# Will this change to a Trainium2 kernel pass its check?

The kernel runs 3 model parts in a row (tinystar, lstm, stablelm) on the 8 cores of one Trainium2 chip. It is written with Tile and Bass and kept as a source tree under src/, which a build step joins into one file. The check builds it, runs it in the instruction-level simulator with the race detector on, and compares the outputs with a reference. The source before the change passes.

## The change

~~~diff
--- a/src/duet.py
+++ b/src/duet.py
@@ -37,37 +37,43 @@
     def spread(self, s):
         n = heads.rotate(s, self.sl)
         heads.spread(s, self.arena, self.c, self.sl, n)
-    def warm(self, n):
-        return lambda s: cell.warm(s, self.arena, self.c, self.ls, n)
     def pieces(self):
         low, high = (0, 1), (2, 3)
         return (
-            (self.pump(1), self.second_drive, self.own_inputs(0), self.by_step(2), self.by_step(3), self.drive(1, low), self.turn(2), self.warm(4)),
-            (self.pump(1), self.own_inputs(1), self.drive(1, high), self.turn(4), self.warm(6)),
-            (self.pump(1), self.project(0), self.first_rows, self.by_step(4), self.turn(4), self.warm(6)),
-            (self.pump(1), self.by_step(5), self.own_inputs(2), self.drive(2, low), self.drive(2, high), self.statistics, self.turn(3), self.warm(4)),
-            (self.pump(1), self.turned, self.by_step(6), self.turn(4), self.warm(6)),
-            (self.pump(1), self.by_step(7), self.own_inputs(3), self.drive(3, low), self.drive(3, high), self.qkv(0), self.warm(4)),
-            (self.pump(1), self.qkv(1), self.project(1), self.turn(4), self.warm(4)),
-            (self.pump(1), self.spread, self.project(2), self.turn(4), self.warm(6)),
+            (self.pump(1), self.second_drive, self.own_inputs(0), self.by_step(2), self.by_step(3), self.drive(1, low), self.turn(1)),
+            (self.pump(1), self.own_inputs(1), self.drive(1, high), self.turn(3)),
+            (self.pump(1), self.project(0), self.first_rows, self.by_step(4), self.by_step(5), self.drive(2, low), self.turn(2)),
+            (self.pump(1), self.own_inputs(2), self.drive(2, high), self.statistics, self.by_step(6), self.by_step(7), self.turn(3)),
+            (self.pump(1), self.own_inputs(3), self.turned, self.drive(3, low), self.turn(2)),
+            (self.pump(1), self.drive(3, high), self.qkv(0)),
+            (self.pump(1), self.qkv(1), self.project(1), self.turn(1)),
+            (self.pump(1), self.qkv(2), self.project(2)),
         )
-    def run(self, x, send_outputs):
+    def sends(self):
+        ls, sl, gather = self.ls, self.sl, self.exchange.gather
+        inputs = lambda n: lambda: start.send_inputs(ls, self.exchange, n)
+        tokens = lambda n: lambda: self.outputs.tokens(self.exchange, ls, n)
+        rows = lambda i: lambda: self.outputs.rows(self.exchange, ls, i)
+        return ((inputs(4), inputs(5)), (inputs(6), inputs(7)), (lambda: gather(sl.x[:], ls.first[:]),), (tokens(0), tokens(1)),
+                (tokens(2), tokens(3), rows(0)), (tokens(4), tokens(5)), (tokens(6), tokens(7), rows(1)), (rows(2),))
+    def run(self, x, outputs):
+        self.outputs = outputs
         lanes, arena, c, ls, sl = self.lanes, self.arena, self.c, self.ls, self.sl
         start.turned(lanes, arena, c, ls, x, self.exchange)
         start.start_state(lanes, arena, c, ls)
         with Section(lanes, "wait") as s:
-            self.keys.turn(s, 4)
-        for n, pieces in enumerate(self.pieces()):
-            steps.run(lanes, arena, c, ls, n, self.exchange, pieces)
-            if n == 2:
-                self.exchange.gather(sl.x[:], ls.first[:])
+            self.keys.turn(s, 5)
+        for n, (pieces, sends) in enumerate(zip(self.pieces(), self.sends())):
+            steps.run(lanes, arena, c, ls, n, self.exchange, pieces, sends)
             if n == 3:
                 norm.power(lanes, c, sl)
         with Section(lanes, "last_rows") as s:
             self.stream.pump(s, len(self.stream.loads) - self.stream.sent)
             self.keys.turn(s, 32 - self.keys.next)
+            self.spread(s)
             self.project(3)(s)
-        send_outputs()
+        outputs.rows(self.exchange, ls, 3)
+        outputs.store(0)
         with Section(lanes, "decode") as s:
             d = attend.Decode(s, arena, c, sl)
             d.prepare()
--- a/src/lstm/cell.py
+++ b/src/lstm/cell.py
@@ -2,6 +2,10 @@
 from src.lstm.config import CELL, FORGET, FT, IN, KT, OUT, PER, PITCH, SEQS
 def gates_of(arena, i):
     return arena.bank(2 * (i % 2), 2)
+def fold(s, p):
+    both = p.w_in[:, 0:2, :]
+    s.dve.mark(s.lanes.nc.vector.tensor_tensor(both, both, p.w_in[:, FT:KT, :], Alu.add))
+    s.done(s.dve, p.w_in)
 def by_step(s, lane, p, i, t):
     src = p.xt[2 * i + t]
     view = src[:].rearrange("p r (f b) -> p f b r", f=FT)
@@ -14,8 +18,8 @@
     s.claim(s.pe, ("inputs", i), ("gates", i % 2))
     for q in quarters:
         out = gates[:, q * PITCH + steps[0] * SEQS:q * PITCH + (steps[-1] + 1) * SEQS]
-        for k in range(KT):
-            nc.tensor.matmul(out, lhsT=p.w_in[:, k, q * P:(q + 1) * P], rhs=p.xs[i][:, steps[0]:steps[-1] + 1, k % FT, :], start=i > 0 and q % 2 == 0 and k == 0, stop=False,
+        for k in range(FT):
+            nc.tensor.matmul(out, lhsT=p.w_in[:, k, q * P:(q + 1) * P], rhs=p.xs[i][:, steps[0]:steps[-1] + 1, k, :], start=i > 0 and q % 2 == 0 and k == 0, stop=False,
                              skip_group_check=True)
         last = nc.tensor.matmul(out, lhsT=p.b_in[:, q * P:(q + 1) * P], rhs=c.ones[:, 0:len(steps) * SEQS], start=False, stop=False,
                                 skip_group_check=True)
@@ -31,11 +35,6 @@
                 first = s.pe.mark(last)
     s.done(s.pe, p.w_back, arena.pairs[i % 2], at=s.pe.mark(last))
     return first, s.pe.n
-def warm(s, arena, c, p, n):
-    s.claim(s.pe, 7)
-    for _ in range(n):
-        last = s.lanes.nc.tensor.matmul(arena.bank(7), lhsT=c.ident[:], rhs=p.w_back[:, 0, :], start=True, stop=True)
-    s.done(s.pe, p.w_back, c.ident, arena.pairs[3], at=s.pe.mark(last))
 def advance(s, arena, p, i, t, ready):
     nc, gates = s.lanes.nc, gates_of(arena, i)
     view = gates.rearrange("p (q n) -> p q n", n=PITCH)[:, :, t * SEQS:(t + 1) * SEQS]
--- a/src/lstm/plan.py
+++ b/src/lstm/plan.py
@@ -15,7 +15,7 @@
         self.prod = act.take("ls_prod", [P, 2, SEQS], F32)
         self.xsend = act.take("ls_xsend", [P, STEPS, FT, PER], BF16)
         self.yt = act.take("ls_yt", [P, 2, SEQS], BF16)
-        self.y1 = act.take("ls_y1", [SEQS, STEPS, P], BF16)
+        self.y1 = [act.take(f"ls_y1{i}", [SEQS, 2, P], BF16) for i in range(4)]
         self.y0 = arena.region("act", skip=46080).take("y0", [P, FT * P], BF16)
         const = arena.region("const", skip=11 * 1024)
         self.w_own = const.take("ls_w_own", [P, KT, P], BF16)
--- a/src/lstm/project.py
+++ b/src/lstm/project.py
@@ -20,10 +20,10 @@
         last = nc.tensor.transpose(ps[:, t * P:(t + 1) * P], p.yt[:, t, :], c.ident[:])
     n = s.pe.mark(last)
     s.act.wait(s.pe, n)
-    s.give(bank, s.act, s.act.mark(nc.scalar.copy(p.y1[:, 2 * i:2 * i + 2, :].rearrange("p t u -> p (t u)"), ps)))
+    s.give(bank, s.act, s.act.mark(nc.scalar.copy(p.y1[i][:].rearrange("p t u -> p (t u)"), ps)))
     s.done(s.pe, p.w_own, p.state[i], p.yt, c.ident, arena.pairs[bank // 2])
     s.done(s.dve, p.yt, p.b_own, p.xown, arena.pairs[bank // 2])
-    s.done(s.act, p.y1, arena.pairs[bank // 2])
+    s.done(s.act, p.y1[i], arena.pairs[bank // 2])
 def first_rows(s, arena, c, p, bank):
     nc = s.lanes.nc
     ps = arena.bank16(bank)[:, 0:P]
--- a/src/lstm/start.py
+++ b/src/lstm/start.py
@@ -1,5 +1,6 @@
 from src.common.order import Section
 from src.common.types import P
+from src.lstm import cell
 from src.lstm.config import EARLY, FIRST_I, FT, KT, PER, SEQS
 def turned(lanes, arena, c, p, x, exchange):
     nc = lanes.nc
@@ -42,6 +43,7 @@
         s.act.wait(s.pe, n)
         s.act.mark(nc.scalar.copy(p.cell[0][:], ps[:, 0:SEQS]))
         s.act.mark(nc.scalar.copy(p.b_own[:], ps[:, SEQS:SEQS + 1]))
+        cell.fold(s, p)
         s.done(s.pe, *p.h0, p.c0, p.b_row, c.ident, arena.pairs[2])
         s.done(s.dve, p.h0t, arena.pairs[2])
         s.done(s.act, p.cell[0], p.b_own, arena.pairs[2])
--- a/src/lstm/steps.py
+++ b/src/lstm/steps.py
@@ -1,8 +1,6 @@
 from src.common.order import Section
 from src.lstm import cell
-from src.lstm.config import EARLY, STEPS
-from src.lstm.start import send_inputs
-def run(lanes, arena, c, p, n, exchange, pieces):
+def run(lanes, arena, c, p, n, exchange, pieces, after):
     i, t = divmod(n, 2)
     with Section(lanes, f"step{n}") as s:
         if n == 0:
@@ -22,6 +20,6 @@
         for piece in pieces:
             piece(s)
     exchange.gather(p.state[i][:, t], p.send[t][:])
-    if EARLY + n < STEPS:
-        send_inputs(p, exchange, EARLY + n)
+    for piece in after:
+        piece()
 
--- /dev/null
+++ b/src/outputs.py
@@ -0,0 +1,25 @@
+from src.common.types import BF16, P
+from src.lstm.config import SEQS, STEPS
+from src.tinystar.config import D
+PARTS = 8
+class Outputs:
+    def __init__(self, nc, outs):
+        self.nc, self.outs = nc, outs
+        self.y0 = nc.dram_tensor("y0all", [P, 8, D], BF16, addr_space="Shared")
+        self.y1 = [nc.dram_tensor(f"y1all{i}", [SEQS, 8, 2 * P], BF16, addr_space="Shared") for i in range(STEPS // 2)]
+    def buffers(self):
+        return [self.y0[:, :, :], *(t[:, :, :] for t in self.y1)]
+    def tokens(self, exchange, ls, n):
+        cols = slice(n * D // PARTS, (n + 1) * D // PARTS)
+        exchange.gather(self.y0[:, :, cols], ls.y0[:, cols])
+    def rows(self, exchange, ls, i):
+        exchange.gather(self.y1[i][:, :, :], ls.y1[i][:].rearrange("b t u -> b (t u)"))
+    def store(self, n):
+        if n == 0:
+            self.nc.sync.dma_start(out=self.outs[0].rearrange("(i c) d -> i c d", c=8), in_=self.y0[:, :, :])
+        for i, t in enumerate(self.y1):
+            for k in range(2):
+                first = (2 * i + k) * SEQS
+                rows = self.outs[1][first:first + SEQS, :].rearrange("b (r u) -> b r u", u=P)
+                self.nc.sync.dma_start(out=rows, in_=t[:, :, k * P:(k + 1) * P])
+
--- a/src/schedule.py
+++ b/src/schedule.py
@@ -3,40 +3,40 @@
 from src.common.exchange import Exchange
 from src.common.order import Lanes, Section
 from src.common.stream import Stream
-from src.common.types import BF16, P
 from src.duet import Duet
+from src.outputs import PARTS, Outputs
 from src.lstm import load as lstm_load
-from src.lstm.config import SEQS, STEPS
+from src.lstm.config import STEPS
 from src.lstm.plan import Plan as LstmPlan
 from src.stablelm import load as stablelm_load
 from src.stablelm.keys import Keys
 from src.stablelm.plan import Plan as StablelmPlan
 from src.tinystar import layers as tinystar
 from src.tinystar import load as tinystar_load
-from src.tinystar.config import D
 from src.tinystar.plan import Plan as TinystarPlan
-SENDS = 2 + STEPS + STEPS + 1 + 2 + 2 + 1
+SENDS = 2 + STEPS + STEPS + 1 + PARTS + STEPS // 2 + 2 + 1
 def all_loads(ins, c, ts, ls, sl):
     first, second = tinystar_load.loads(ins, ts, 0), tinystar_load.loads(ins, ts, 1)
-    keys = stablelm_load.cache(sl.keys, ins["stablelm_k_past"])
+    halves = stablelm_load.cache(sl.keys, ins["stablelm_k_past"], 2)
+    keys = [halves[i:i + 2] for i in range(0, len(halves), 2)]
     values = stablelm_load.cache(sl.values, ins["stablelm_v_past"], 2)
     w_q, w_k, w_v, w_o = stablelm_load.weights(ins, sl)
     slots = ts.slots.tensors
     w_back, w_in, h0a, h0b, c0, *rest = lstm_load.loads(ins, c, ls)
     start = [w_v.over(slots[6]), w_in.over(slots[0]), w_back.over(slots[1]), h0a.over(slots[0]), h0b.over(slots[1]), c0.over(slots[6]), *rest]
     wkv, w_q1, w_o1 = second[:3]
-    return [*first, *keys[:2], wkv, w_q1, w_o1, *second[3:9], w_q, w_k, *keys[2:4], *second[9:], *keys[4:7], *start, keys[7], *values, w_o]
+    return [*first, *keys[0], *keys[1], wkv, w_q1, w_o1, *second[3:9], w_q, w_k, *keys[2], *keys[3], *second[9:], *keys[4], *start,
+            *(half for pair in keys[5:] for half in pair), *values, w_o]
 def run(tc, ins, outs):
     nc = tc.nc
     arena, lanes = Arena(nc), Lanes(tc)
     ts, ls, sl = TinystarPlan(arena), LstmPlan(arena), StablelmPlan(arena)
-    y0all = nc.dram_tensor("y0all", [P, 8, D], BF16, addr_space="Shared")
-    y1all = nc.dram_tensor("y1all", [SEQS, 8, STEPS * P], BF16, addr_space="Shared")
+    outputs = Outputs(nc, outs)
     c = Consts(lanes, arena)
     stream = Stream(lanes)
     stream.add(all_loads(ins, c, ts, ls, sl))
     keys = Keys(lanes, arena, c, sl)
-    buffers = [*(t[:] for t in (*ts.kvall, *ls.xt, *ls.state, sl.x, *sl.mixall, sl.y2all)), y0all[:, :, :], y1all[:, :, :]]
+    buffers = [*(t[:] for t in (*ts.kvall, *ls.xt, *ls.state, sl.x, *sl.mixall, sl.y2all)), *outputs.buffers()]
     vectors = lanes.dma("sl_vectors")
     with Exchange(tc, SENDS, buffers) as exchange:
         def between():
@@ -45,14 +45,7 @@
         def before_last():
             with Section(lanes, "sl_columns") as s:
                 stablelm_load.columns(s, arena, c, sl, 4)
-        tinystar.run(lanes, arena, c, ts, stream, exchange, ins, between, before_last)
-        def send_outputs():
-            exchange.gather(y0all[:, :, :], ls.y0[:])
-            exchange.gather(y1all[:, :, :], ls.y1[:].rearrange("b s u -> b (s u)"))
-            nc.sync.dma_start(out=outs[0].rearrange("(i c) d -> i c d", c=8), in_=y0all[:, :, :])
-            for n in range(STEPS):
-                rows = outs[1][n * SEQS:(n + 1) * SEQS, :].rearrange("b (r u) -> b r u", u=P)
-                nc.sync.dma_start(out=rows, in_=y1all[:, :, n * P:(n + 1) * P])
-        Duet(lanes, arena, c, ls, sl, keys, stream, exchange).run(ts.x, send_outputs)
+        tinystar.run(lanes, arena, c, ts, stream, exchange, ins, between, before_last, keys)
+        Duet(lanes, arena, c, ls, sl, keys, stream, exchange).run(ts.x, outputs)
     nc.sync.dma_start(out=outs[2][:, :], in_=sl.y2all[:].rearrange("b r n -> b (r n)"))
 
--- a/src/stablelm/heads.py
+++ b/src/stablelm/heads.py
@@ -20,21 +20,18 @@
         s.give(6 + h, lane)
         s.done(lane, p.ht, p.vec, arena.pairs[3])
     s.done(s.pe, p.xn, c.ident, arena.pairs[3])
-def project(s, arena, c, p, part):
+def project(s, arena, c, p, n):
     nc = s.lanes.nc
-    s.claim(s.pe, 6 + part)
-    for n in ((0, 1), (2,))[part]:
-        ps = arena.bank(6 + part)[:, n % 2 * OWN:(n % 2 + 1) * OWN]
-        for k in range(KT):
-            nc.tensor.matmul(ps, lhsT=p.ht[:, k, :], rhs=p.w[n][:, k, :], start=n != 1 and k == 0, stop=False, skip_group_check=True)
-        bias = p.bias[:, n * OWN:(n + 1) * OWN]
-        last = nc.tensor.matmul(ps, lhsT=c.ones[:, 0:P], rhs=bias, start=False, stop=True, skip_group_check=True)
-        s.done(s.pe, p.w[n], at=s.pe.mark(last))
-    lane, do = (s.dve, nc.vector.tensor_copy) if part else (s.act, nc.scalar.copy)
-    lane.wait(s.pe, s.pe.n)
-    cols = slice(0, 2 * OWN) if part == 0 else slice(2 * OWN, 3 * OWN)
-    s.give(6 + part, lane, lane.mark(do(p.qkv[:, cols], arena.bank(6 + part)[:, 0:cols.stop - cols.start])))
-    s.done(s.pe, p.ht, p.bias, c.ones, arena.pairs[3])
+    bank, cols = 6 + n % 2, slice(n * OWN, (n + 1) * OWN)
+    s.claim(s.pe, bank)
+    ps = arena.bank(bank)[:, 0:OWN]
+    for k in range(KT):
+        nc.tensor.matmul(ps, lhsT=p.ht[:, k, :], rhs=p.w[n][:, k, :], start=k == 0, stop=False)
+    k = s.pe.mark(nc.tensor.matmul(ps, lhsT=c.ones[:, 0:P], rhs=p.bias[:, cols], start=False, stop=True))
+    lane, do = (s.dve, nc.vector.tensor_copy) if n % 2 else (s.act, nc.scalar.copy)
+    lane.wait(s.pe, k)
+    s.give(bank, lane, lane.mark(do(p.qkv[:, cols], ps)))
+    s.done(s.pe, p.ht, p.w[n], p.bias, c.ones, arena.pairs[3])
     s.done(lane, p.qkv, arena.pairs[3])
 def rotate(s, p):
     nc = s.lanes.nc
--- a/src/stablelm/keys.py
+++ b/src/stablelm/keys.py
@@ -23,6 +23,7 @@
             k = s.pe.mark(last)
             lane.wait(s.pe, k)
             self.copied[q] = (lane, lane.mark((nc.scalar.copy if lane is s.act else nc.vector.tensor_copy)(block, ps)))
+            s.give(4 + q % 2, *self.copied[q])
             s.done(s.pe, tensor, self.c.ident, self.arena.pairs[2])
             s.done(lane, tensor, self.arena.pairs[2])
         self.next += n
--- a/src/tinystar/ffn.py
+++ b/src/tinystar/ffn.py
@@ -40,7 +40,7 @@
                                                 bias=p.vec[l][:, B_UP + t:B_UP + t + 1]))
         groups.append(n)
     return groups
-def run(lanes, arena, c, p, l, stream, loads):
+def run(lanes, arena, c, p, l, cached, stream, loads):
     pairs = arena.pairs
     with Section(lanes, f"out{l}") as s:
         w_o = p.slots.take()
@@ -52,6 +52,8 @@
         s.done(s.dve, pairs[1], *p.x)
     norm.power(lanes, c, p)
     with Section(lanes, f"ffn{l}") as s:
+        if l:
+            cached.turn(s, 3, (s.act,))
         tiles = normed(s, arena, c, p, l, G_M, B_M)
         s.done(s.dve, p.mv, p.xn)
         ups = [p.slots.take() for _ in range(4)]
--- a/src/tinystar/layers.py
+++ b/src/tinystar/layers.py
@@ -1,18 +1,18 @@
 from src.tinystar import attend, ffn, project, start
 from src.tinystar.config import E, LAYERS
-def run(lanes, arena, c, p, stream, exchange, ins, between, before_last):
+def run(lanes, arena, c, p, stream, exchange, ins, between, before_last, keys):
     gap, vectors = start.run(lanes, arena, c, p, stream, ins)
     for l in range(LAYERS):
-        project.run(lanes, arena, c, p, l)
+        project.run(lanes, arena, c, p, l, keys)
         exchange.gather(p.kvall[l][:], p.kv[:])
         if l == 0:
             start.later(lanes, arena, c, p, ins, gap, vectors)
-        attend.run(lanes, arena, c, p, l, stream, (7, 10)[l])
+        attend.run(lanes, arena, c, p, l, stream, (7, 12)[l])
         if l == 0:
             start.second_vectors(lanes, arena, c, p)
             lanes.nc.gpsimd.memset(p.qt[E:E + 1, :, :], 0.0)
             between()
         else:
             before_last()
-        ffn.run(lanes, arena, c, p, l, stream, ((1, 6), (1, 14))[l])
+        ffn.run(lanes, arena, c, p, l, keys, stream, ((1, 8), (1, 12))[l])
 
--- a/src/tinystar/project.py
+++ b/src/tinystar/project.py
@@ -47,9 +47,11 @@
     s.done(s.pe, p.ht, *arena.pairs[1:])
     s.done(s.dve, p.qt, p.vec[l])
     s.done(s.act, p.qt, p.vec[l])
-def run(lanes, arena, c, p, l):
+def run(lanes, arena, c, p, l, cached):
     norm.power(lanes, c, p)
     with Section(lanes, f"project{l}") as s:
+        if l:
+            cached.turn(s, 3, (s.act,))
         tiles = normed(s, arena, c, p, l, G_A, B_A)
         s.done(s.dve, p.mv, p.xn, *p.x)
         keys_values(s, arena, p, l, tiles)
~~~

## Review

The diff calls Keys.turn from two new places, project1 and ffn1, with a third argument (s.act,), and adds s.give(4 + q % 2, ...) in src/stablelm/keys.py. Which banks does turn write, what does it wait for before each write, and does it accept that third argument?

~~~text
$ cat -n src/stablelm/keys.py | sed -n '1,40p'
1	from src.common.types import P
2	from src.stablelm.config import CHUNK
3	BLOCK = 4
4	class Keys:
5	    def __init__(self, lanes, arena, c, p):
6	        self.nc, self.arena, self.c, self.p = lanes.nc, arena, c, p
7	        self.next, self.section, self.copied = 0, None, {}
8	    def turn(self, s, n, lanes=None):
9	        if self.section is not s:
10	            self.section, self.copied = s, {}
11	        nc, lanes = self.nc, lanes or (s.dve, s.act)
12	        for q in range(self.next, self.next + n):
13	            at, ps = q * BLOCK % CHUNK, self.arena.bank16(4 + q % 2)
14	            tensor = self.p.keys[q * BLOCK // CHUNK]
15	            block = tensor[:, at:at + BLOCK, :].rearrange("p b n -> p (b n)")
16	            lane = lanes[q % len(lanes)]
17	            s.arrived(s.pe, tensor)
18	            s.claim(s.pe, 4 + q % 2)
19	            if q - 2 in self.copied:
20	                s.pe.wait(*self.copied[q - 2])
21	            for i in range(8):
22	                last = nc.tensor.transpose(ps[:, i * P:(i + 1) * P], block[:, i * P:(i + 1) * P], self.c.ident[:])
23	            k = s.pe.mark(last)
24	            lane.wait(s.pe, k)
25	            self.copied[q] = (lane, lane.mark((nc.scalar.copy if lane is s.act else nc.vector.tensor_copy)(block, ps)))
26	            s.done(s.pe, tensor, self.c.ident, self.arena.pairs[2])
27	            s.done(lane, tensor, self.arena.pairs[2])
28	        self.next += n
~~~

Those lines show that turn writes banks 4 and 5, accepts lanes, and orders itself by arrived, claim and the copied table. The diff puts turn(s, 3, (s.act,)) first in section project1. Which banks do normed and the projections of src/tinystar/project.py write afterwards, and with which claims?

~~~text
$ cat -n src/tinystar/project.py | sed -n '1,62p'
1	from src.common import norm
2	from src.common.order import Section
3	from src.common.types import P, Act, Alu
4	from src.tinystar.config import B_A, B_KV, B_Q, D, E, G_A, HALF, HEADS, KT, PER, ROWS, SCALE
5	def normed(s, arena, c, p, l, gain, bias):
6	    vec = p.vec[l]
7	    ready = norm.centre(s, p.xn[:, 0:HALF], p.x[0][:], p)
8	    ready = norm.centre(s, p.xn[:, HALF:D], p.x[1][:], p)
9	    tiles = []
10	    for h, lane in enumerate((s.dve, s.act)):
11	        ps = arena.bank16(6 + h)
12	        n = norm.turn(s, c, 6 + h, ps, [p.xn[:, k::KT] for k in range(3 * h, 3 * h + 3)], ready)
13	        lane.wait(s.pe, n)
14	        for i in range(3):
15	            k = 3 * h + i
16	            out = norm.scale(s, lane, p.ht[:, k, :], ps[:, i * P:(i + 1) * P], vec[:, gain + k:gain + k + 1], vec[:, bias + k:bias + k + 1])
17	            tiles.append((lane, out))
18	    return tiles
19	def chain(s, out, weights, p, tiles):
20	    for k in range(KT):
21	        s.pe.wait(*tiles[k])
22	        last = s.lanes.nc.tensor.matmul(out, lhsT=weights(k), rhs=p.ht[:, k, :], start=k == 0, stop=k == KT - 1)
23	    return s.pe.mark(last)
24	def keys_values(s, arena, p, l, tiles):
25	    out = arena.bank(0)[:, 0:P]
26	    n = chain(s, out, lambda k: p.wkv[l][:, k, :], p, tiles)
27	    s.dve.wait(s.pe, n)
28	    s.dve.mark(s.lanes.nc.vector.tensor_scalar(p.kv[:], out, p.vec[l][:, B_KV:B_KV + 1], None, Alu.add))
29	    s.done(s.dve, p.kv, arena.pairs[0])
30	    s.done(s.pe, p.wkv[l], arena.pairs[0])
31	def queries(s, arena, p, l, w, tiles):
32	    nc = s.lanes.nc
33	    for n in range(HEADS // 2):
34	        out = arena.bank(2 + n)[:, 0:P]
35	        ready = chain(s, out, lambda k: w[:, k, n * P:(n + 1) * P], p, tiles)
36	        for half, lane in enumerate((s.act, s.dve)):
37	            h, rows = 2 * n + half, slice(half * E, (half + 1) * E)
38	            dst = p.qt[0:E, h // PER, :].rearrange("p (m h i) -> p m h i", h=PER, i=ROWS)[:, :, h % PER, :]
39	            src, bias = out[rows].rearrange("p (m i) -> p m i", i=ROWS), p.vec[l][rows, B_Q + h:B_Q + h + 1]
40	            lane.wait(s.pe, ready)
41	            if half:
42	                lane.mark(nc.vector.tensor_scalar(dst, src, SCALE, bias, Alu.mult, Alu.add))
43	            else:
44	                lane.mark(nc.scalar.activation(dst, src, Act.Identity, bias=bias, scale=SCALE))
45	            s.done(lane, arena.pairs[1 + n // 2])
46	    p.slots.free(s, w)
47	    s.done(s.pe, p.ht, *arena.pairs[1:])
48	    s.done(s.dve, p.qt, p.vec[l])
49	    s.done(s.act, p.qt, p.vec[l])
50	def run(lanes, arena, c, p, l):
51	    norm.power(lanes, c, p)
52	    with Section(lanes, f"project{l}") as s:
53	        tiles = normed(s, arena, c, p, l, G_A, B_A)
54	        s.done(s.dve, p.mv, p.xn, *p.x)
55	        keys_values(s, arena, p, l, tiles)
56	        s.done(s.pe, p.xn, c.ident)
57	        queries(s, arena, p, l, p.slots.take(), tiles)
58	        s.done(s.dve, p.ht, p.rstd)
59	        s.done(s.act, p.ht)
~~~

Those lines show normed using banks 6 and 7, keys_values bank 0, and queries banks from 2 up without a claim; keys_values waits tiles[k] for each k, the later ones from s.act. In ffn1 the diff also turns keys before normed. In src/tinystar/ffn.py, what does PE write to pairs[2] afterwards and what wait stands before that write?

~~~text
$ cat -n src/tinystar/ffn.py | sed -n '1,80p'
1	from src.common import norm
2	from src.common.order import Section
3	from src.common.types import P, Act, Alu
4	from src.tinystar.config import B_M, B_UP, D, EPS, FFN, G_M, HALF, KT
5	from src.tinystar.project import normed
6	UP_BANKS = (4, 5, 0, 1, 4, 5)
7	def residual(s, arena, c, p, l, lhs, weights, row, ready):
8	    nc, n = s.lanes.nc, 6 * len(weights)
9	    for h in range(2):
10	        cols, out = slice(h * HALF, (h + 1) * HALF), arena.bank(2 + h)[:, 0:HALF]
11	        for k in range(n):
12	            ready(k)
13	            s.arrived(s.pe, weights[k // 6])
14	            nc.tensor.matmul(out, lhsT=lhs[:, k, :], rhs=weights[k // 6][:, k % 6, cols], start=k == 0, stop=False)
15	        bias = p.rows[l][:, row + cols.start:row + cols.stop]
16	        m = s.pe.mark(nc.tensor.matmul(out, lhsT=c.ones[:, 0:P], rhs=bias, start=False, stop=True))
17	        s.dve.wait(s.pe, m)
18	        s.dve.mark(nc.vector.tensor_tensor(p.x[h][:], p.x[h][:], out, Alu.add))
19	        s.dve.wait_self()
20	        s.dve.mark(nc.vector.bn_stats(p.st[:, h, :], p.x[h][:]))
21	def up(s, arena, p, l, weights, tiles):
22	    nc, groups = s.lanes.nc, []
23	    for g, bank in enumerate(UP_BANKS):
24	        if g >= 4:
25	            s.pe.wait(s.act, groups[g - 4])
26	        for i in range(4):
27	            t = 4 * g + i
28	            w = weights[t // 6][:, :, t % 6::6]
29	            for k in range(KT):
30	                s.pe.wait(*tiles[k])
31	                last = nc.tensor.matmul(arena.bank(bank)[:, i * P:(i + 1) * P], lhsT=w[:, k, :], rhs=p.ht[:, k, :], start=k == 0, stop=k == KT - 1)
32	            if i == 3 or t % 6 == 5:
33	                n = s.pe.mark(last)
34	            if t % 6 == 5:
35	                p.slots.free(s, weights[t // 6])
36	        s.act.wait(s.pe, n)
37	        for i in range(4):
38	            t = 4 * g + i
39	            n = s.act.mark(nc.scalar.activation(p.hid[:, t, :], arena.bank(bank)[:, i * P:(i + 1) * P], Act.Gelu_apprx_tanh,
40	                                                bias=p.vec[l][:, B_UP + t:B_UP + t + 1]))
41	        groups.append(n)
42	    return groups
43	def run(lanes, arena, c, p, l, stream, loads):
44	    pairs = arena.pairs
45	    with Section(lanes, f"out{l}") as s:
46	        w_o = p.slots.take()
47	        residual(s, arena, c, p, l, p.mix, [w_o], 0, lambda k: None)
48	        p.slots.free(s, w_o)
49	        stream.pump(s, loads[0])
50	        norm.finish_stats(s, p, EPS)
51	        s.done(s.pe, p.mix, p.rows[l], c.ones, pairs[1])
52	        s.done(s.dve, pairs[1], *p.x)
53	    norm.power(lanes, c, p)
54	    with Section(lanes, f"ffn{l}") as s:
55	        tiles = normed(s, arena, c, p, l, G_M, B_M)
56	        s.done(s.dve, p.mv, p.xn)
57	        ups = [p.slots.take() for _ in range(4)]
58	        groups = up(s, arena, p, l, ups, tiles)
59	        s.done(s.pe, p.ht, p.xn, pairs[0], pairs[2], pairs[3])
60	        s.done(s.act, p.ht, p.hid, p.vec[l], pairs[0], pairs[2], pairs[3])
61	        stream.pump(s, loads[1])
62	        downs = [p.slots.take() for _ in range(4)]
63	        residual(s, arena, c, p, l, p.hid, downs, D, lambda k: s.pe.wait(s.act, groups[k // 4]))
64	        p.slots.free(s, *downs)
65	        s.done(s.pe, p.hid, p.rows[l], pairs[1], c.ident, c.ones)
66	        norm.finish_stats(s, p, EPS)
67	        s.done(s.dve, p.ht, p.vec[l], pairs[1], pairs[3], *p.x)
~~~

up at lines 23-31 writes banks 4 and 5 without a claim; the one wait written in up before the first matmul of group 0 is on tiles[0], and lines 10-17 of src/tinystar/project.py put tiles[0] on s.dve, not on s.act where the new turn copies. Open hazard: overwrite of bank 4 under the copy. Which lane runs centre and what does norm.turn wait for?

~~~text
$ grep -rnE . src/common/norm.py
1:from src.common.types import P, Act, Alu
2:def stats(s, chunks, p, eps):
3:    for i, x in enumerate(chunks):
4:        s.dve.mark(s.lanes.nc.vector.bn_stats(p.st[:, i, :], x))
5:    finish_stats(s, p, eps)
6:def finish_stats(s, p, eps):
7:    nc = s.lanes.nc
8:    s.dve.wait_self()
9:    s.dve.mark(nc.vector.bn_aggr(p.mv[:], p.st[:]))
10:    s.dve.wait_self()
11:    s.dve.mark(nc.vector.tensor_scalar(p.rstd[:], p.mv[:, 1:2], eps, None, Alu.add))
12:    s.done(s.dve, p.st, p.mv, p.rstd)
13:def power(lanes, c, p):
14:    lanes.nc.gpsimd.tensor_tensor(p.rstd[:], p.rstd[:], c.minus_half[:], Alu.pow)
15:def centre(s, out, x, p):
16:    return s.dve.mark(s.lanes.nc.vector.tensor_scalar(out, x, p.mv[:, 0:1], p.rstd[:, 0:1], Alu.subtract, Alu.mult))
17:def turn(s, c, bank, ps, tiles, ready):
18:    s.claim(s.pe, bank)
19:    s.pe.wait(s.dve, ready)
20:    for n, t in enumerate(tiles):
21:        last = s.lanes.nc.tensor.transpose(ps[:, n * P:(n + 1) * P], t, c.ident[:])
22:    return s.pe.mark(last)
23:def scale(s, lane, out, ps, gain, bias):
24:    nc = s.lanes.nc
25:    if lane is s.dve:
26:        return lane.mark(nc.vector.tensor_scalar(out, ps, gain, bias, Alu.mult, Alu.add))
27:    return lane.mark(nc.scalar.activation(out, ps, Act.Identity, bias=bias, scale=gain))
~~~

Section, claim, give, done, arrived and mark come from src/common/order.py, from which an unchanged line of src/schedule.py, shown in the diff, imports Lanes and Section. How do claim and give order a bank between lanes inside one section?

~~~text
$ cat -n src/common/order.py | sed -n '1,80p'
1	class Lane:
2	    def __init__(self, engine, sem):
3	        self.engine, self.sem, self.n, self.seen = engine, sem, 0, {}
4	    def mark(self, inst, by=1):
5	        inst.then_inc(self.sem, by)
6	        self.n += by
7	        return self.n
8	    def wait(self, other, n):
9	        if n > self.seen.get(other, 0):
10	            self.engine.wait_ge(other.sem, n)
11	            self.seen[other] = n
12	    def wait_self(self):
13	        self.wait(self, self.n)
14	class Lanes:
15	    def __init__(self, tc):
16	        nc = tc.nc
17	        self.tc, self.nc = tc, nc
18	        self.pe = Lane(nc.tensor, tc.alloc_semaphore("lane_pe"))
19	        self.act = Lane(nc.scalar, tc.alloc_semaphore("lane_act"))
20	        self.dve = Lane(nc.vector, tc.alloc_semaphore("lane_dve"))
21	        self.pool = Lane(nc.gpsimd, tc.alloc_semaphore("lane_pool"))
22	        self.sp = Lane(nc.sync, None)
23	        self.dmas = []
24	    def dma(self, name):
25	        lane = Lane(None, self.tc.alloc_semaphore(name))
26	        self.dmas.append(lane)
27	        return lane
28	class Section:
29	    def __init__(self, lanes, name):
30	        self.lanes, self.name, self.keys, self.credits, self.arrivals = lanes, name, {}, {}, {}
31	        self.pe, self.act, self.dve, self.pool, self.sp = lanes.pe, lanes.act, lanes.dve, lanes.pool, lanes.sp
32	    def _all(self):
33	        return [self.pe, self.act, self.dve, self.pool, self.sp, *self.lanes.dmas]
34	    def __enter__(self):
35	        for lane in self._all():
36	            lane.n, lane.seen = 0, {}
37	        self.guard = self.lanes.tc.tile_critical(name=self.name, done=self.keys)
38	        self.guard.__enter__()
39	        return self
40	    def done(self, lane, *tensors, at=None):
41	        self.keys.setdefault((lane.sem, lane.n if at is None else at), []).extend(t[:] for t in tensors)
42	    def give(self, what, lane, n=None):
43	        self.credits.setdefault(what, []).append((lane, lane.n if n is None else n))
44	    def claim(self, lane, *what):
45	        for one in what:
46	            for other, n in self.credits.pop(one, ()):
47	                lane.wait(other, n)
48	    def arrived(self, lane, tensor):
49	        for dma, n in self.arrivals.get(tensor.name, ()):
50	            lane.wait(dma, n)
51	    def load(self, lane, out, in_, *tensors, engine=None):
52	        n = lane.mark((engine or self.lanes.nc.sync).dma_start(out=out, in_=in_), 16)
53	        if tensors:
54	            self.done(lane, *tensors)
55	        return n
56	    def __exit__(self, *args):
57	        if args[0] is None:
58	            for lane in self._all():
59	                if lane.n:
60	                    self.keys.setdefault((lane.sem, lane.n), [])
61	        return self.guard.__exit__(*args)
~~~

norm.py lines 15-22 show centre on s.dve and turn claiming its own bank and waiting on s.dve; order.py lines 44-47 show that claim waits only for given credits, and up makes no claim. Hence nothing read so far makes PE wait for the second act copy before up's first matmul. Are there other turn calls that alter the block numbers q in ffn1?

~~~text
$ grep -rnE '\.turn\(|self\.next|keys\.next|Keys\(|arrivals|CHUNK|FFN =|HEADS =|EARLY =|def cache|def pump|\.pump\(' src
src/duet.py:11:        return lambda s: self.keys.turn(s, n)
src/duet.py:12:    def pump(self, n):
src/duet.py:13:        return lambda s: self.stream.pump(s, n)
src/duet.py:45:            (self.pump(1), self.second_drive, self.own_inputs(0), self.by_step(2), self.by_step(3), self.drive(1, low), self.turn(2), self.warm(4)),
src/duet.py:46:            (self.pump(1), self.own_inputs(1), self.drive(1, high), self.turn(4), self.warm(6)),
src/duet.py:47:            (self.pump(1), self.project(0), self.first_rows, self.by_step(4), self.turn(4), self.warm(6)),
src/duet.py:48:            (self.pump(1), self.by_step(5), self.own_inputs(2), self.drive(2, low), self.drive(2, high), self.statistics, self.turn(3), self.warm(4)),
src/duet.py:49:            (self.pump(1), self.turned, self.by_step(6), self.turn(4), self.warm(6)),
src/duet.py:50:            (self.pump(1), self.by_step(7), self.own_inputs(3), self.drive(3, low), self.drive(3, high), self.qkv(0), self.warm(4)),
src/duet.py:51:            (self.pump(1), self.qkv(1), self.project(1), self.turn(4), self.warm(4)),
src/duet.py:52:            (self.pump(1), self.spread, self.project(2), self.turn(4), self.warm(6)),
src/duet.py:59:            self.keys.turn(s, 4)
src/duet.py:67:            self.stream.pump(s, len(self.stream.loads) - self.stream.sent)
src/duet.py:68:            self.keys.turn(s, 32 - self.keys.next)
src/tinystar/config.py:2:TOKENS, D, HEADS, E, FFN = 1024, 768, 12, 64, 3072
src/tinystar/start.py:39:        stream.pump(s, 2)
src/tinystar/project.py:12:        n = norm.turn(s, c, 6 + h, ps, [p.xn[:, k::KT] for k in range(3 * h, 3 * h + 3)], ready)
src/tinystar/ffn.py:49:        stream.pump(s, loads[0])
src/tinystar/ffn.py:61:        stream.pump(s, loads[1])
src/tinystar/attend.py:140:        stream.pump(s, loads)
src/tinystar/attend.py:150:                a.turn(g, j)
src/schedule.py:38:    keys = Keys(lanes, arena, c, sl)
src/common/stream.py:33:    def pump(self, s, n=1):
src/common/stream.py:41:            s.arrivals.setdefault(load.tensor.name, []).append((lane, lane.n))
src/common/order.py:30:        self.lanes, self.name, self.keys, self.credits, self.arrivals = lanes, name, {}, {}, {}
src/common/order.py:49:        for dma, n in self.arrivals.get(tensor.name, ()):
src/lstm/config.py:8:EARLY = 4
src/stablelm/config.py:7:CHUNK = 16
src/stablelm/plan.py:2:from src.stablelm.config import BATCH, CHUNK, GROUPS, HALF, HEADS, KT, OWN, PER, ROT, RUN
src/stablelm/plan.py:21:        self.keys = [keys.take(f"sl_k{i}", [P, CHUNK, RUN], BF16) for i in range(BATCH // CHUNK)]
src/stablelm/plan.py:22:        self.values = [arena.region(name, skip=skip).take(f"sl_v{i}", [P, CHUNK, RUN], BF16) for i, (name, skip) in enumerate(VALUES)]
src/stablelm/attend.py:2:from src.stablelm.config import CHUNK, E, GROUPS, HEADS, OWN, PER, SCALE
src/stablelm/attend.py:17:            keys = p.keys[b // CHUNK]
src/stablelm/attend.py:20:                last = nc.tensor.matmul(ps[:, at:at + 8], lhsT=keys[:, b % CHUNK, pair * P:(pair + 1) * P], rhs=p.qx[:, :, b],
src/stablelm/attend.py:78:            values, at = p.values[b // CHUNK], b % PER * 8
src/stablelm/attend.py:81:                last = nc.tensor.matmul(ps[:, at:at + 8], lhsT=values[:, b % CHUNK, pair * P:(pair + 1) * P], rhs=p.px[g][:, pair, :, b % PER],
src/stablelm/load.py:4:from src.stablelm.config import BATCH, CHUNK, E, GROUPS, KT, OWN, PER
src/stablelm/load.py:32:def cache(tensors, src, parts=1):
src/stablelm/load.py:33:    n = CHUNK // parts
src/stablelm/load.py:35:    return [Load(t, (t[:, k * n:(k + 1) * n, :], view(CHUNK * i + k * n))) for i, t in enumerate(tensors) for k in range(parts)]
(47 lines in all)
~~~

The question whether the simulator judges races by semaphore order or by simulated overlap decides how an unordered write of bank 4 comes out. Which lines of docs/ describe the race detector and what it compares?

~~~text
$ grep -rnE '[Rr]ace|happens.before|vector clock' docs
(library or docs, not printed)
~~~

The src grep shows the printed turn calls of keys in duet.py, so with the diff project1 takes q 0-2 and ffn1 q 3-5, q 4 in bank 4. The matches in docs/SKILL.md did not show how races are judged; line 168 mentions a kernel that races and names a page to read. Does lib/ define the detector's order?

~~~text
$ grep -rnE 'race_detect|RaceDetect|[Rr]ace condition|data race|happens.before' lib/concourse
(library or docs, not printed)
~~~

src/common/stream.py:33-41 holds pump and arrivals. In the changed schedule keys come as two halves per tensor, those of keys[5:] behind start, and turn now runs in project1 too. What does a pump claim and record for its section?

~~~text
$ cat -n src/common/stream.py | sed -n '1,50p'
1	RING = 10
2	class Load:
3	    def __init__(self, tensor, *copies):
4	        self.tensor, self.copies, self.names = tensor, copies, [tensor.name]
5	    def over(self, *tensors):
6	        self.names += [t.name for t in tensors]
7	        return self
8	class Slots:
9	    def __init__(self, tensors):
10	        self.tensors, self.put, self.got = tensors, 0, 0
11	    def free(self, s, *tensors):
12	        s.done(s.pe, *tensors)
13	        for t in tensors:
14	            s.give(t.name, s.pe)
15	    def load(self, view):
16	        self.put += 1
17	        t = self.tensors[(self.put - 1) % len(self.tensors)]
18	        return Load(t, (t[:], view))
19	    def halves(self, low, high):
20	        load = self.load(low)
21	        half = load.tensor.shape[0] // 2
22	        return Load(load.tensor, (load.tensor[0:half], low), (load.tensor[half:], high))
23	    def take(self):
24	        self.got += 1
25	        return self.tensors[(self.got - 1) % len(self.tensors)]
26	class Stream:
27	    def __init__(self, lanes):
28	        self.lanes = lanes
29	        self.rings = [lanes.dma(f"ring{i}") for i in range(RING)]
30	        self.loads, self.sent = [], 0
31	    def add(self, loads):
32	        self.loads += loads
33	    def pump(self, s, n=1):
34	        for load in self.loads[self.sent:self.sent + n]:
35	            lane = self.rings[self.sent % RING]
36	            s.sp.wait(lane, lane.n)
37	            s.claim(s.sp, *load.names)
38	            for out, in_ in load.copies:
39	                s.load(lane, out, in_)
40	            s.done(lane, load.tensor)
41	            s.arrivals.setdefault(load.tensor.name, []).append((lane, lane.n))
42	            self.sent += 1
~~~

stream.py lines 33-42 show a pump claims names and records arrivals for its section; done fills the keys that a section hands to tile_critical (order.py lines 37-41), and whether keys are sent in time was not shown. The lib grep pointed to race_detector.pyi:75-241. Does the detector compare clocks, making an unordered PSUM pair a failure whatever the simulated times?

~~~text
$ cat -n lib/concourse/race_detector.pyi | sed -n '100,179p'
(library or docs, not printed)
~~~

The fold of the diff adds a write of w_in on s.dve inside src/lstm/start.py's start_state section. Its hazard is PE reading w_in before the fold, in the matmuls of src/lstm/cell.py that the diff cuts from KT to FT. Which lines of src/lstm/start.py hold that section?

~~~text
$ cat -n src/lstm/start.py | sed -n '1,75p'
1	from src.common.order import Section
2	from src.common.types import P
3	from src.lstm.config import EARLY, FIRST_I, FT, KT, PER, SEQS
4	def turned(lanes, arena, c, p, x, exchange):
5	    nc = lanes.nc
6	    half = FT // 2 * P
7	    with Section(lanes, "handover") as s:
8	        ready = [s.act.mark(nc.scalar.copy(p.y0[:, 0:half], x[0][:])), s.dve.mark(nc.vector.tensor_copy(p.y0[:, half:], x[1][:]))]
9	        s.done(s.act, x[0])
10	        s.done(s.dve, x[1])
11	        for h, lane in enumerate((s.act, s.dve)):
12	            s.pe.wait(lane, ready[h])
13	            ps = arena.bank16(6 + h)
14	            for f in range(FT // 2):
15	                at = (3 * h + f) * P
16	                last = nc.tensor.transpose(ps[:, f * P:(f + 1) * P], p.y0[:, at:at + P], c.ident[:])
17	            n = s.pe.mark(last)
18	            lane.wait(s.pe, n)
19	        for h, (lane, do) in enumerate(((s.act, nc.scalar.copy), (s.dve, nc.vector.tensor_copy))):
20	            src = arena.bank16(6 + h)[:, 0:half].rearrange("p (f i) -> p f i", i=P)[:, :, FIRST_I:].rearrange("p f (s b) -> p f s b", b=PER)
21	            lane.mark(do(p.xsend[:].rearrange("p s f b -> p f s b")[:, 3 * h:3 * h + 3], src))
22	            s.done(lane, p.xsend)
23	        s.done(s.act, p.y0, arena.pairs[3])
24	        s.done(s.dve, p.y0, arena.pairs[3])
25	        s.done(s.pe, p.y0, c.ident, arena.pairs[3])
26	    for n in range(EARLY):
27	        send_inputs(p, exchange, n)
28	def send_inputs(p, exchange, n):
29	    exchange.gather(p.xt[n][:], p.xsend[:, n].rearrange("p f b -> p (f b)"))
30	def start_state(lanes, arena, c, p):
31	    nc = lanes.nc
32	    with Section(lanes, "start_state") as s:
33	        ps = arena.bank16(4)
34	        for k in range(KT):
35	            last = nc.tensor.transpose(ps[:, k * SEQS:(k + 1) * SEQS], p.h0[k // 4][:, k % 4 * P:(k % 4 + 1) * P], c.ident[0:SEQS, 0:SEQS])
36	        n = s.pe.mark(last)
37	        s.dve.wait(s.pe, n)
38	        s.dve.mark(nc.vector.tensor_copy(p.h0t[:].rearrange("p k b -> p (k b)"), ps[:, 0:KT * SEQS]))
39	        ps = arena.bank16(5)
40	        nc.tensor.transpose(ps[:, 0:SEQS], p.c0[:], c.ident[0:SEQS, 0:SEQS])
41	        n = s.pe.mark(nc.tensor.transpose(ps[:, SEQS:SEQS + 1], p.b_row[:], c.ident[0:1, 0:1]))
42	        s.act.wait(s.pe, n)
43	        s.act.mark(nc.scalar.copy(p.cell[0][:], ps[:, 0:SEQS]))
44	        s.act.mark(nc.scalar.copy(p.b_own[:], ps[:, SEQS:SEQS + 1]))
45	        s.done(s.pe, *p.h0, p.c0, p.b_row, c.ident, arena.pairs[2])
46	        s.done(s.dve, p.h0t, arena.pairs[2])
47	        s.done(s.act, p.cell[0], p.b_own, arena.pairs[2])
~~~

start.py lines 30-47 show start_state has no pump, so the fold relies on w_in having been pumped earlier; the .pyi lines read did not settle the PSUM rule. Before Duet the diff's pumps and list order both move. Which loads do src's loaders build, so that w_in's position can be compared with the pumped sum?

~~~text
$ grep -rnE 'Load\(|\.load\(|\.halves\(|return \[|def loads|pump\(s, 2\)|in range\(4\)' src
src/duet.py:74:            for g in range(4):
src/duet.py:76:            for g in range(4):
src/tinystar/start.py:39:        stream.pump(s, 2)
src/tinystar/plan.py:24:        self.pt = [act.take(f"ts_pt{i}", [P, 512], BF16) for i in range(4)]
src/tinystar/ffn.py:26:        for i in range(4):
src/tinystar/ffn.py:37:        for i in range(4):
src/tinystar/ffn.py:57:        ups = [p.slots.take() for _ in range(4)]
src/tinystar/ffn.py:62:        downs = [p.slots.take() for _ in range(4)]
src/tinystar/attend.py:57:        for m in range(4):
src/tinystar/attend.py:106:        for m in range(4):
src/tinystar/attend.py:113:        for m in range(4):
src/tinystar/load.py:7:    return s.load(lane, p.xn[:], view.rearrange("i c d -> i (c d)"), p.xn)
src/tinystar/load.py:10:    return Load(p.wkv[l], (p.wkv[l][:, :, 0:E], view("tinystar_w_k")), (p.wkv[l][:, :, E:P], view("tinystar_w_v")))
src/tinystar/load.py:12:    load = lambda out, in_: s.load(lane, out, in_, engine=None if l else s.lanes.nc.scalar)
src/tinystar/load.py:42:    loads = [p.slots.load(view("tinystar_w_q")), p.slots.halves(w_o[0], w_o[1])]
src/tinystar/load.py:43:    return loads + [p.slots.load(up[:, :, b * D:(b + 1) * D]) for b in range(4)] + [p.slots.load(down[b]) for b in range(4)]
src/tinystar/load.py:44:def loads(ins, p, l):
src/tinystar/load.py:45:    return [key_value_weights(ins, p, l), *blocks(ins, p, l)]
src/schedule.py:28:    return [*first, *keys[:2], wkv, w_q1, w_o1, *second[3:9], w_q, w_k, *keys[2:4], *second[9:], *keys[4:7], *start, keys[7], *values, w_o]
src/common/arena.py:28:        self.pairs = [nc.alloc_psum_tensor(f"banks{2 * i}{2 * i + 1}", [P, 1024], F32) for i in range(4)]
src/common/stream.py:18:        return Load(t, (t[:], view))
src/common/stream.py:20:        load = self.load(low)
src/common/stream.py:22:        return Load(load.tensor, (load.tensor[0:half], low), (load.tensor[half:], high))
src/common/stream.py:39:                s.load(lane, out, in_)
src/common/order.py:33:        return [self.pe, self.act, self.dve, self.pool, self.sp, *self.lanes.dmas]
src/common/consts.py:21:            s.load(self.loaded, self.core[:], count[:, bass.ds(self.pid, 1)], self.core, count)
src/lstm/project.py:6:    s.load(lane, p.xown[:, 2 * i:2 * i + 2, :], src, p.xown, p.xs[i])
src/lstm/plan.py:8:        self.state = [act.take(f"ls_state{i}", [P, 2, KT, SEQS], BF16) for i in range(4)]
src/lstm/plan.py:10:        self.xs = [act.take(f"ls_xs{i}", [P, 2, FT, SEQS], BF16) for i in range(4)]
src/lstm/load.py:7:    return Load(w, *((w[:, :, q * P:(q + 1) * P], view[:, g, bass.ds(pid, 1), :, :].rearrange("p c k u -> p (c k) u")) for q, g in enumerate(GATES)))
src/lstm/load.py:10:def loads(ins, c, p):
src/lstm/load.py:12:    b_in = Load(p.b_in, *((p.b_in[:, q * P:(q + 1) * P], bias[:, g, bass.ds(c.pid, 1), :].rearrange("o c u -> o (c u)")) for q, g in enumerate(GATES)))
src/lstm/load.py:16:    h0 = [Load(t, (t[:], ins["lstm_h0"][:, i * HID // 2:(i + 1) * HID // 2])) for i, t in enumerate(p.h0)]
src/lstm/load.py:17:    return [gate_columns(c.pid, p.w_back, ins["lstm_w_back"]), gate_columns(c.pid, p.w_in, ins["lstm_w_in"]), *h0, Load(p.c0, (p.c0[:], c0)),
src/lstm/load.py:18:            Load(p.b_row, (p.b_row[:], b_row)), b_in, Load(p.w_own, (p.w_own[:], w_own))]
src/build.py:152:        return [x.decode() for x in lines]
src/stablelm/load.py:7:        s.load(lane, p.rows[n * KT:(n + 1) * KT, :], ins[name].rearrange("(r p) -> r p", p=P))
src/stablelm/load.py:9:        s.load(lane, p.bias[:, n * OWN:(n + 1) * OWN], ins[name].rearrange("(o n) -> o n", o=1))
src/stablelm/load.py:11:        s.load(lane, p.cs16[:, n, :], ins[name][0:1, :].partition_broadcast(P).rearrange("p o n -> p (o n)"))
src/stablelm/load.py:35:    return [Load(t, (t[:, k * n:(k + 1) * n, :], view(CHUNK * i + k * n))) for i, t in enumerate(tensors) for k in range(parts)]
(43 lines in all)
~~~

The grep gave the counts: each layer has 11 loads, lstm gives 8, plus w_v. Start ends at 11+4+3+6+2+4+2+2+9 = 43; pumps give 2+7+1+8+12+1+12 = 43, taking start.py:39 as run once, so w_in is likely sent. Bank 4 in ffn1 stays unprotected. Does the check report it?

## Verdict

1. The change adds Keys.turn(s, 3, (s.act,)) before normed in project1 and ffn1. Blocks q 0-2 fall in project1 and q 3-5 in ffn1; keys.py:13 puts q 4 in bank 4, q 3 and 5 in bank 5.
2. Before, those sections held no key copies; up (ffn.py:21-31) could write banks 4 and 5 without a claim.
3. In project1, keys_values (project.py:19-26) waits for each tiles[k], including the s.act tiles, which follow the three copies on that lane. Only then does queries write banks 4 and 5. Closed.
4. In ffn1 the q 5 transposes wait for the copy of q 3 (act count 1). The copy of q 4 is act count 2. normed claims banks 6 and 7 and waits on DVE (norm.py:17-19). up group 0 then writes bank 4 at k = 0 after waiting tiles[0], which is on DVE (project.py:10-17). The act wait comes at k = 3. The new give stores a credit, but up never claims. The act read of bank 4 and the PE write have no order.
5. Loads: 43 pumped, 43 needed through start, with start.py:39 likely run once; closed on counts. The fold of w_in carries a done key; PE's later reads were not opened, so that hazard is open but lighter. Y1 splitting and output gathers were not followed either and stay open.
6. The detector's PSUM rule was not read. Likely result: data race at the up matmul in bank 4.

Forecast: data race.

## The check

~~~text
tile_stack_tinystar_lstm_stablelm.py: 33 modules, 1501 lines
E   concourse.bass_interp.WorkerRaceCondition: Worker process crashed during simulation: 1 (exit code 1), 2 (exit code 1), 3 (exit code 1), 4 (exit code 1), 5 (exit code 1), 6 (exit code 1), 7 (exit code 1), 8 (exit code 1)
E   Worker 1 raised bass_rust.PsumBankConflict: PSUM bank conflict (core 0): PE WRITE(banks45) and the earlier Activation READ(banks45) both use PSUM bank 4, partitions 0-31, and nothing orders them: the earlier instruction is Activation instruction #127 and engine PE is only synchronized with Activation instructions through #126. Two engines may not access one 2048-byte PSUM bank within the same 32-partition quadrant at the same time, reads included and whether or not their bytes overlap (here partitions 0-127 on Activation and 0-127 on PE): the bank is one single-ported RAM per partition and the hardware does not arbitrate. On trn2 the NEFF runs to completion and NRT reports TRAINIUM_NC_ERROR_TYPE_PSUM_COLLISION (NRT_EXEC_COMPLETED_WITH_ERR, code 1004), a colliding read can return corrupted data and a colliding Activation or DVE write is mostly dropped; measured for every pairing of a PE write, an Activation read or write and a DVE read or write in one block, clean across quadrants and across banks. Order the two with a semaphore wait, or put them on different banks. (neuron-cc's s
E   Prior Instruction I-1823 : ACT TensorCopy wait:S[ring3]>=32 out=[dt.bfloat16@timed_kernel/sl_k1_192_set:[[4096, 128], [1, 1024]]] in=[dt.bfloat16@banks45_set:[[2048, 128], [1, 1024]]]  update:S[lane_act]++1 layer=timed_kernel
E   Current Instruction I-1853 :  PE Matmult wait:S[ring8]>=32 out=[dt.float32@banks45_set:[[1024, 128], [1, 128]]] in=[dt.bfloat16@timed_kernel/ts_ht_101_set:[[768, 128], [1, 128]], dt.bfloat16@timed_kernel/ts_w5_136_set:[[4608, 128], [6, 128]]] start_tensor_calc=True stop_tensor_calc=False tile_size=(128, 128) tile_position=(0, 0)  layer=timed_kernel
E   Prior READ AP: PhysicalAccessPattern(ap=[[2048, 128], [1, 1024]], offset=0, dtype=dt.bfloat16, dynamic_ap_info=None, memref='banks45', memsetref='banks45_set', shape_register=None, bass_ap=None)
E   Current WRITE AP: PhysicalAccessPattern(ap=[[1024, 128], [1, 128]], offset=0, dtype=dt.float32, dynamic_ap_info=None, memref='banks45', memsetref='banks45_set', shape_register=None, bass_ap=None)
E   Prior Instruction Traceback:
E     File "test_sim_stack_tinystar_lstm_stablelm.py", line 1161, in test_tile_stack_tinystar_lstm_stablelm
E       _rtest()
E     File "test_sim_stack_tinystar_lstm_stablelm.py", line 867, in test_tile_stack_tinystar_lstm_stablelm
E       _ret = tile_stack_tinystar_lstm_stablelm_kernel(tc, ins, outs)
E     File "src/main.py:9, in tile_stack_tinystar_lstm_stablelm_kernel
E       schedule__run(tc, ins, outs)
E     File "src/schedule.py:48, in schedule__run
E       tinystar_layers__run(lanes, arena, c, ts, stream, exchange, ins, between, before_last, keys)
E     File "src/tinystar/layers.py:17, in tinystar_layers__run
E       tinystar_ffn__run(lanes, arena, c, p, l, keys, stream, ((1, 8), (1, 12))[l])
E     File "src/tinystar/ffn.py:56, in tinystar_ffn__run
E       cached.turn(s, 3, (s.act,))
E     File "src/stablelm/keys.py:25, in turn
E       self.copied[q] = (lane, lane.mark((nc.scalar.copy if lane is s.act else nc.vector.tensor_copy)(block, ps)))
E   Current Instruction Traceback:
E     File "test_sim_stack_tinystar_lstm_stablelm.py", line 1161, in test_tile_stack_tinystar_lstm_stablelm
E       _rtest()
E     File "test_sim_stack_tinystar_lstm_stablelm.py", line 867, in test_tile_stack_tinystar_lstm_stablelm
E       _ret = tile_stack_tinystar_lstm_stablelm_kernel(tc, ins, outs)
E     File "src/main.py:9, in tile_stack_tinystar_lstm_stablelm_kernel
E       schedule__run(tc, ins, outs)
E     File "src/schedule.py:48, in schedule__run
E       tinystar_layers__run(lanes, arena, c, ts, stream, exchange, ins, between, before_last, keys)
E     File "src/tinystar/layers.py:17, in tinystar_layers__run
E       tinystar_ffn__run(lanes, arena, c, p, l, keys, stream, ((1, 8), (1, 12))[l])
E     File "src/tinystar/ffn.py:60, in tinystar_ffn__run
E       groups = tinystar_ffn__up(s, arena, p, l, ups, tiles)
E     File "src/tinystar/ffn.py:31, in tinystar_ffn__up
E       last = nc.tensor.matmul(arena.bank(bank)[:, i * common_types__P:(i + 1) * common_types__P], lhsT=w[:, k, :], rhs=p.ht[:, k, :], start=k == 0, stop=k == tinystar_config__KT - 1)
E   (The other workers' errors are in this exception's `raised`, and on stderr.)
1 failed
~~~

## Finding the cause

The run answered that the check reports it: PE only knows act through instruction 126, and the copy of q 4 is 127, reading bank 4. The remaining question is whether a claim in up, which consumes the credits that turn now gives for banks 4 and 5, is enough for the whole check.

The message names PSUM bank 4: the act copy from src/stablelm/keys.py line 25 reads it, the PE matmul from src/tinystar/ffn.py line 31 writes it, and nothing orders the two. The change put cached.turn(s, 3, (s.act,)) first in ffn1, where q 3, 4 and 5 use banks 5, 4 and 5. The transposes of q 5 wait for the copy of q 3, the first act mark of the section. The copy of q 4 is the second. Then up starts group 0 in bank 4 after tiles[0], a DVE mark that follows the copy of q 3 but not that of q 4; the act tiles are waited for from k = 3. The change made turn give a credit for the bank, but up never claims it, so that credit orders nothing.

~~~diff
--- a/src/tinystar/ffn.py
+++ b/src/tinystar/ffn.py
@@ -21,6 +21,7 @@
 def up(s, arena, p, l, weights, tiles):
     nc, groups = s.lanes.nc, []
     for g, bank in enumerate(UP_BANKS):
+        s.claim(s.pe, bank)
         if g >= 4:
             s.pe.wait(s.act, groups[g - 4])
         for i in range(4):
~~~

PE waits for act count 2 before the first matmul of group 0, so the bank 4 conflict should go away, with the early key turns kept. The check likely passes; the later output gathers and the fold of w_in were not followed to the end and are the places where another fault could still show.

~~~text
tile_stack_tinystar_lstm_stablelm.py: 33 modules, 1502 lines
Relative error of output 0 in the simulator: 4.693e-03
Relative error of output 1 in the simulator: 4.977e-03
Relative error of output 2 in the simulator: 6.113e-03
1 passed
~~~

## Why

The change put cached.turn(s, 3, (s.act,)) first in section ffn1 of src/tinystar/ffn.py. There Activation copies block q 4 out of PSUM bank 4 (banks45). The q 5 transposes wait for the q 3 copy, and up's first matmul into bank 4 waits for tiles[0], a DVE mark; neither covers the q 4 copy. The failing run reported PsumBankConflict: that matmul's write and the read by Activation instruction 127 were unordered, PE being synchronized through 126. The changed turn gave a credit for the bank, but up made no claim. Adding s.claim(s.pe, bank) to up's loop, the only edit between the runs, made the check pass. Here the credit for bank 4 did not order the q 4 copy before up's matmul until up claimed it; the source before the change had no key copy in ffn1 and passed without that claim.

Read before the verdict: src/stablelm/keys.py:1-40, src/tinystar/project.py:1-62, src/tinystar/ffn.py:1-80, src/common/order.py:1-80, src/common/stream.py:1-50, lib/concourse/race_detector.pyi:100-179, src/lstm/start.py:1-75.
